# Will this change to a Trainium2 kernel pass its check?

The kernel runs 3 model parts in a row (bertb, ebf, cerebras) on the 8 cores of one Trainium2 chip. It is written with Tile and Bass and kept as a source tree under src/, which a build step joins into one file. The check builds it, runs it in the instruction-level simulator with the race detector on, and compares the outputs with a reference. The source before the change passes.

## The change

~~~diff
--- a/src/bertb/attend_order.py
+++ b/src/bertb/attend_order.py
@@ -1,7 +1,6 @@
 from src.bertb import attend, project
 from src.bertb.attend import CHUNKS, N_KEY
 from src.bertb.config import SEG0, T
-from src.common import tables
 PIECES = [(c, u, piece) for c in range(len(CHUNKS)) for u in range(len(attend.units(c))) for piece in range(3)]
 EARLY = 18
 VALUES = [(c, i) for c in range(3) for i in range(project.CHUNKS[c][1] // 128)]
@@ -26,7 +25,6 @@
     nc.tensor.wait_ge(s.act, n.act)
     nc.tensor.wait_ge(s.dve, n.dve)
     nc.tensor.wait_ge(s.pool, 12)
-    tables.load(k, tables.LOG_EXP)
     nc.scalar.wait_ge(s.pe, n.pe)
     nc.vector.wait_ge(s.pe, n.pe)
     for edge in (slice(SEG0 - 4, SEG0), slice(T, T + 8)):
--- a/src/bertb/load.py
+++ b/src/bertb/load.py
@@ -2,13 +2,13 @@
 from src.bertb.config import D, SEG0, SEGS, WIN
 from src.bertb.plan import B_DOWN, B_O, PE_OUT
 def first(k):
-    load(k, k.nc.sync, 0, ("x0", "wk"))
-    load(k, k.nc.scalar, 1, ("x1", "wk", "wq", "x3", "wv"))
+    load(k, k.nc.sync, 0, ("x1", "wk"))
+    load(k, k.nc.scalar, 1, ("x0", "wk", "wq", "x2", "wv"))
     k.nc.sync.wait_ge(k.s.dve, 1)
     for i, name in enumerate("kqv"):
         b = bass.AP(k.ins[f"bertb_b_{name}"], 0, [[192, 1], [1, 192]])
         k.nc.sync.dma_start(out=k.t["rows0"][0:1, 192 * i : 192 * i + 192], in_=b).then_inc(k.s.first["row"], 16)
-    load(k, k.nc.sync, 0, ("wq", "x2", "x4", "wv"))
+    load(k, k.nc.sync, 0, ("wq", "x3", "x4", "wv"))
 def load(k, engine, half, names):
     tiles = k.ins["bertb_x"][:, :].rearrange("(t p) d -> p t d", p=128)
     for name in names:
--- a/src/bertb/plan.py
+++ b/src/bertb/plan.py
@@ -21,6 +21,7 @@
         ("gm_bm", [120, 2, D], BF16, 70208),
         ("pm", [128, 12], F32, 73280),
         ("nm", [128, 16], BF16, 73344),
+        ("bkq", [128, 3], F32, 73376),
         ("y0a", [128, 384], BF16, 73568),
         ("y0b", [120, D], BF16, 75104),
     ]
@@ -41,7 +42,7 @@
         ("tmp1", [120, D], F32, 29952),
     ]
     return A.table(arena, A.WORK, A.END, first + over_xs + ffn)
-PE_PROJECT, PE_ATTEND, PE_VEC, PE_OUT, PE_NORM, PE_UP, PE_DOWN, PE_END = 1, 17, 20, 23, 25, 29, 53, 58
+PE_PROJECT, PE_ATTEND, PE_VEC, PE_OUT, PE_NORM, PE_UP, PE_DOWN, PE_END = 1, 18, 21, 24, 26, 30, 54, 59
 ATT = {"sc": 48, "mx": 48, "nm": 16, "rw": 16, "rc": 5, "st": 50, "ex": 50, "av": 50, "mv": 5}
 B_KQV, B_O, B_DOWN = 0, 576, 1344
 def units(ins):
--- a/src/bertb/project.py
+++ b/src/bertb/project.py
@@ -1,10 +1,12 @@
 from concourse import bass
 from src.bertb.config import HALF, HEAD, SEG0, T
 from src.bertb.plan import B_KQV, PE_ATTEND
-from src.common.mm import accumulate
-from src.common.types import ACT, ALU
+from src.common import tables
+from src.common.mm import accumulate, warm
+from src.common.tally import Tally
+from src.common.types import ACT, ALU, U32
 CHUNKS = ((0, 512), (512, 512), (1024, 256))
-SELECT = 8
+ON_ACT = (1, 3, 5, 7)
 def frames(k, n):
     nc, s, t = k.nc, k.s, k.t
     nc.gpsimd.wait_ge(s.pool, n.pool)
@@ -17,67 +19,79 @@
     for name in ("ka", "kb"):
         nc.gpsimd.memset(t[name][64:65, :], 1.0).then_inc(s.pool, 1)
     return n._replace(pool=n.pool + 8)
-def select(k, n):
-    nc, s, par = k.nc, k.s, k.t["par"]
-    rows = k.t["rows0"][0:1, B_KQV : B_KQV + 576].rearrange("p (i c) -> p i c", i=3)
-    nc.vector.wait_ge(s.first["row"], 48)
-    nc.vector.wait_ge(s.dve, n.dve)
-    for i, (w, p) in enumerate([(rows, 1)] + [(k.t["wkqv"][:, i], 128) for i in range(3)]):
-        if i:
-            nc.vector.wait_ge(s.first["w" + "kqv"[i - 1]], 32)
-        nc.vector.tensor_scalar(w[:, :, 0:64], w[:, :, 0:64], par[0:p, 1:2], None, ALU.mult).then_inc(s.dve, 1)
-        nc.vector.wait_ge(s.dve, n.dve + 2 * i + 1)
-        nc.vector.scalar_tensor_tensor(w[:, :, 0:64], w[:, :, 128:192], par[0:p, 0:1], w[:, :, 0:64], ALU.mult, ALU.add).then_inc(s.dve, 1)
-def transposes(k, n, lo, hi):
-    nc, s, t = k.nc, k.s, k.t
-    for i in range(lo, hi):
-        bank = i % 4
-        nc.tensor.wait_ge(s.first[f"x{i // 2}"], 16)
-        if i >= 4:
-            nc.tensor.wait_ge(s.act if i % 2 else s.dve, (n.act if i % 2 else n.dve) + evacs(i - 4))
-        for c in range(6):
-            op = nc.tensor.transpose(k.arena.bank16(bank, 128, 128, 128 * c), t["xs"][:, i, 128 * c : 128 * c + 128], t["ident"][:])
-        op.then_inc(s.pe, 1)
-        src = k.arena.bank16(bank, 128, 768).rearrange("p (c q) -> p c q", c=6)
-        dst = t["xT"][:, :, 128 * i : 128 * i + 128]
-        pe = n.pe + i + 2 * (i // 4) + 1
-        if i % 2:
-            nc.scalar.wait_ge(s.pe, pe)
-            nc.scalar.copy(dst, src).then_inc(s.act, 1)
-        else:
-            nc.vector.wait_ge(s.pe, pe)
-            nc.vector.tensor_copy(dst, src).then_inc(s.dve, 1)
-def evacs(i):
-    return i // 2 + 1 + 2 * (i // 4) + (SELECT if i % 2 == 0 and i >= 4 else 0)
-def chunk(k, n, c):
-    nc, s, t = k.nc, k.s, k.t
+def emit(k, n):
+    y = Tally(k, n)
+    tables.load(k, tables.LOG_EXP)
+    warm(k, 6, 5)
+    k.nc.tensor.wait_ge(k.s.pool, 4)
+    tiles = {}
+    for i in range(4):
+        tile(k, y, tiles, i)
+    heads = {"row": select(k, y, k.t["rows0"][0:1, B_KQV : B_KQV + 576].rearrange("p (i c) -> p i c", i=3), ("row", 48))}
+    heads["k"] = select(k, y, k.t["wkqv"][:, 0], ("wk", 32))
+    biases(k, y, heads["row"])
+    heads["q"] = select(k, y, k.t["wkqv"][:, 1], ("wq", 32))
+    chunk(k, y, tiles, 0, 0, heads["k"])
+    chunk(k, y, tiles, 0, 1, heads["q"])
+    for i in range(4, 10):
+        tile(k, y, tiles, i)
+    chunk(k, y, tiles, 1, 0)
+    select(k, y, k.t["wkqv"][:, 2], ("wv", 32))
+    chunk(k, y, tiles, 1, 1)
+    chunk(k, y, tiles, 2, 0)
+    chunk(k, y, tiles, 2, 1)
+    assert y.n.pe == PE_ATTEND
+    return y.n
+def select(k, y, w, arrived):
+    rows, i, _ = w.shape
+    k.nc.vector.wait_ge(k.s.first[arrived[0]], arrived[1])
+    mask = k.t["par"][0:rows, 0:1].bitcast(U32).unsqueeze(1).broadcast_to([rows, i, 64])
+    y.wait(k.nc.vector, ("dve", y.n.dve))
+    return y.up("dve", k.nc.vector.copy_predicated(w[:, :, 0:64], mask, w[:, :, 128:192]))
+def biases(k, y, row):
+    nc, t = k.nc, k.t
+    y.wait(nc.tensor, row)
+    for j in range(2):
+        op = nc.tensor.matmul(
+            k.arena.bank(7, 128, 1, j), t["rows0"][:, B_KQV + 192 * j : B_KQV + 192 * j + 128], t["ones"][:, 0:1], start=True, stop=True
+        )
+    y.wait(nc.vector, y.up("pe", op))
+    y.up("dve", nc.vector.tensor_copy(t["bkq"][:, 0:2], k.arena.bank(7, 128, 2)))
+    y.up("dve", nc.vector.tensor_scalar(t["bkq"][:, 2:3], k.arena.bank(7, 128, 1, 1), 0.125, None, ALU.mult))
+def tile(k, y, tiles, i):
+    nc, t = k.nc, k.t
+    bank = i % 4
+    nc.tensor.wait_ge(k.s.first[f"x{i // 2}"], 16)
+    if i >= 4:
+        y.wait(nc.tensor, tiles[i - 4])
+    for c in range(6):
+        op = nc.tensor.transpose(k.arena.bank16(bank, 128, 128, 128 * c), t["xs"][:, i, 128 * c : 128 * c + 128], t["ident"][:])
+    there = y.up("pe", op)
+    src = k.arena.bank16(bank, 128, 768).rearrange("p (c q) -> p c q", c=6)
+    dst = t["xT"][:, :, 128 * i : 128 * i + 128]
+    if i in ON_ACT:
+        y.wait(nc.scalar, there)
+        tiles[i] = y.up("act", nc.scalar.copy(dst, src))
+    else:
+        y.wait(nc.vector, there)
+        tiles[i] = y.up("dve", nc.vector.tensor_copy(dst, src))
+def chunk(k, y, tiles, c, j, weights=None):
+    nc, t = k.nc, k.t
     lo, size = CHUNKS[c]
-    done = min(4 * c + 4, 10)
-    for j in range(2):
-        g = 2 * c + j
-        if c == 0:
-            nc.tensor.wait_ge(s.dve, n.dve + 2 + 4 + 2 * j)
-        if j == 0:
-            nc.tensor.wait_ge(s.act, n.act + done // 2 + g)
-            nc.tensor.wait_ge(s.dve, n.dve + done // 2 + g + (SELECT if c else 0))
-        ps = k.arena.bank(4 + g % 4, 128, size)
-        accumulate(nc, ps, [(t["wkqv"][:, j, i, 0:128], t["xT"][:, i, lo : lo + size]) for i in range(6)], stop=False)
-        bias = t["rows0"][:, B_KQV + 192 * j : B_KQV + 192 * j + 128]
-        accumulate(nc, ps, [(bias, t["ones"][:, 0:size])], start=False).then_inc(s.pe, 1)
-        nc.vector.wait_ge(s.pe, n.pe + done + g + 1)
-        nc.scalar.wait_ge(s.pe, n.pe + done + g + 1)
-        a, b = (t["ka"], t["kb"]) if j == 0 else (t["qa"], t["qbn"])
-        scale = 0.125 if j else 1.0
-        nc.vector.tensor_scalar(a[0:64, lo : lo + size], ps[0:64], scale, None, ALU.mult).then_inc(s.dve, 1)
-        nc.scalar.activation(out=b[0:64, lo : lo + size], in_=ps[64:128], func=ACT.Copy, scale=scale).then_inc(s.act, 1)
-def emit(k, n):
-    k.nc.tensor.wait_ge(k.s.pool, 4)
-    for c in range(3):
-        transposes(k, n, 4 * c, min(4 * c + 4, 10))
-        if c == 0:
-            select(k, n._replace(dve=n.dve + 2))
-        chunk(k, n, c)
-    return n._replace(pe=n.pe + 16, act=n.act + 11, dve=n.dve + 11 + SELECT)
+    g = 2 * c + j
+    y.wait(nc.tensor, *[tiles[i] for i in range(lo // 128, (lo + size) // 128)], *([weights] if weights else []))
+    if g >= 4:
+        y.wait(nc.tensor, *tiles["out"][g - 4])
+    ps = k.arena.bank(4 + g % 4, 128, size)
+    there = y.up("pe", accumulate(nc, ps, [(t["wkqv"][:, j, i, 0:128], t["xT"][:, i, lo : lo + size]) for i in range(6)]))
+    y.wait(nc.vector, there)
+    y.wait(nc.scalar, there)
+    bias, a, b = t["bkq"], (t["ka"], t["qa"])[j][0:64, lo : lo + size], (t["kb"], t["qbn"])[j][0:64, lo : lo + size]
+    second = (0.125, ALU.mult) if j else (None, ALU.bypass)
+    out = [y.up("dve", nc.vector.tensor_scalar(a, ps[0:64], bias[0:64, j : j + 1], second[0], ALU.add, second[1]))]
+    scale = 0.125 if j else 1.0
+    out.append(y.up("act", nc.scalar.activation(out=b, in_=ps[64:128], func=ACT.Identity, bias=bias[64:128, 2 * j : 2 * j + 1], scale=scale)))
+    tiles.setdefault("out", []).append(out)
 def values(k, n, c, i):
     nc, s, t = k.nc, k.s, k.t
     lo, size = CHUNKS[c]
--- /dev/null
+++ b/src/common/tally.py
@@ -0,0 +1,16 @@
+class Tally:
+    def __init__(self, k, n):
+        self.s, self.n = k.s, n
+    def up(self, name, op):
+        self.n = self.n._replace(**{name: getattr(self.n, name) + 1})
+        op.then_inc(getattr(self.s, name), 1)
+        return name, getattr(self.n, name)
+    def wait(self, engine, *marks):
+        last = {}
+        for name, count in marks:
+            last[name] = max(count, last.get(name, 0))
+        for name, count in last.items():
+            engine.wait_ge(getattr(self.s, name), count)
+    def sem(self, mark):
+        return getattr(self.s, mark[0]), mark[1]
+
~~~

## Review

The change rewrites the projection stage of bertb, adds a tile bkq and moves the table load. What do lines 1 to 80 of the old src/bertb/project.py do, with their bank use, waits and counts?

~~~text
$ cat -n src/bertb/project.py | sed -n '1,80p'
1	from concourse import bass
2	from src.bertb.config import HALF, HEAD, SEG0, T
3	from src.bertb.plan import B_KQV, PE_ATTEND
4	from src.common.mm import accumulate
5	from src.common.types import ACT, ALU
6	CHUNKS = ((0, 512), (512, 512), (1024, 256))
7	SELECT = 8
8	def frames(k, n):
9	    nc, s, t = k.nc, k.s, k.t
10	    nc.gpsimd.wait_ge(s.pool, n.pool)
11	    for name in ("qa", "ka", "kb", "qb"):
12	        nc.gpsimd.memset(t[name][64:128, :], 0.0).then_inc(s.pool, 1)
13	    nc.gpsimd.wait_ge(s.pool, n.pool + 4)
14	    for head in range(2):
15	        nc.gpsimd.memset(t["vab"][:, :, head, HEAD:], 1.0).then_inc(s.pool, 1)
16	    nc.gpsimd.wait_ge(s.pool, n.pool + 6)
17	    for name in ("ka", "kb"):
18	        nc.gpsimd.memset(t[name][64:65, :], 1.0).then_inc(s.pool, 1)
19	    return n._replace(pool=n.pool + 8)
20	def select(k, n):
21	    nc, s, par = k.nc, k.s, k.t["par"]
22	    rows = k.t["rows0"][0:1, B_KQV : B_KQV + 576].rearrange("p (i c) -> p i c", i=3)
23	    nc.vector.wait_ge(s.first["row"], 48)
24	    nc.vector.wait_ge(s.dve, n.dve)
25	    for i, (w, p) in enumerate([(rows, 1)] + [(k.t["wkqv"][:, i], 128) for i in range(3)]):
26	        if i:
27	            nc.vector.wait_ge(s.first["w" + "kqv"[i - 1]], 32)
28	        nc.vector.tensor_scalar(w[:, :, 0:64], w[:, :, 0:64], par[0:p, 1:2], None, ALU.mult).then_inc(s.dve, 1)
29	        nc.vector.wait_ge(s.dve, n.dve + 2 * i + 1)
30	        nc.vector.scalar_tensor_tensor(w[:, :, 0:64], w[:, :, 128:192], par[0:p, 0:1], w[:, :, 0:64], ALU.mult, ALU.add).then_inc(s.dve, 1)
31	def transposes(k, n, lo, hi):
32	    nc, s, t = k.nc, k.s, k.t
33	    for i in range(lo, hi):
34	        bank = i % 4
35	        nc.tensor.wait_ge(s.first[f"x{i // 2}"], 16)
36	        if i >= 4:
37	            nc.tensor.wait_ge(s.act if i % 2 else s.dve, (n.act if i % 2 else n.dve) + evacs(i - 4))
38	        for c in range(6):
39	            op = nc.tensor.transpose(k.arena.bank16(bank, 128, 128, 128 * c), t["xs"][:, i, 128 * c : 128 * c + 128], t["ident"][:])
40	        op.then_inc(s.pe, 1)
41	        src = k.arena.bank16(bank, 128, 768).rearrange("p (c q) -> p c q", c=6)
42	        dst = t["xT"][:, :, 128 * i : 128 * i + 128]
43	        pe = n.pe + i + 2 * (i // 4) + 1
44	        if i % 2:
45	            nc.scalar.wait_ge(s.pe, pe)
46	            nc.scalar.copy(dst, src).then_inc(s.act, 1)
47	        else:
48	            nc.vector.wait_ge(s.pe, pe)
49	            nc.vector.tensor_copy(dst, src).then_inc(s.dve, 1)
50	def evacs(i):
51	    return i // 2 + 1 + 2 * (i // 4) + (SELECT if i % 2 == 0 and i >= 4 else 0)
52	def chunk(k, n, c):
53	    nc, s, t = k.nc, k.s, k.t
54	    lo, size = CHUNKS[c]
55	    done = min(4 * c + 4, 10)
56	    for j in range(2):
57	        g = 2 * c + j
58	        if c == 0:
59	            nc.tensor.wait_ge(s.dve, n.dve + 2 + 4 + 2 * j)
60	        if j == 0:
61	            nc.tensor.wait_ge(s.act, n.act + done // 2 + g)
62	            nc.tensor.wait_ge(s.dve, n.dve + done // 2 + g + (SELECT if c else 0))
63	        ps = k.arena.bank(4 + g % 4, 128, size)
64	        accumulate(nc, ps, [(t["wkqv"][:, j, i, 0:128], t["xT"][:, i, lo : lo + size]) for i in range(6)], stop=False)
65	        bias = t["rows0"][:, B_KQV + 192 * j : B_KQV + 192 * j + 128]
66	        accumulate(nc, ps, [(bias, t["ones"][:, 0:size])], start=False).then_inc(s.pe, 1)
67	        nc.vector.wait_ge(s.pe, n.pe + done + g + 1)
68	        nc.scalar.wait_ge(s.pe, n.pe + done + g + 1)
69	        a, b = (t["ka"], t["kb"]) if j == 0 else (t["qa"], t["qbn"])
70	        scale = 0.125 if j else 1.0
71	        nc.vector.tensor_scalar(a[0:64, lo : lo + size], ps[0:64], scale, None, ALU.mult).then_inc(s.dve, 1)
72	        nc.scalar.activation(out=b[0:64, lo : lo + size], in_=ps[64:128], func=ACT.Copy, scale=scale).then_inc(s.act, 1)
73	def emit(k, n):
74	    k.nc.tensor.wait_ge(k.s.pool, 4)
75	    for c in range(3):
76	        transposes(k, n, 4 * c, min(4 * c + 4, 10))
77	        if c == 0:
78	            select(k, n._replace(dve=n.dve + 2))
79	        chunk(k, n, c)
80	    return n._replace(pe=n.pe + 16, act=n.act + 11, dve=n.dve + 11 + SELECT)
~~~

The old lines 54 to 72 add the bias through PE with no bkq. Hazards: ACT may read bkq in chunk 0, j 0 before DVE writes it, since weights is the mark of select k, taken before biases; bank 7 reuse; bytes of bkq; mask values in par; counts of pe. Where does src/bertb/plan.py place the tiles and what size has rows0?

~~~text
$ cat -n src/bertb/plan.py | sed -n '1,75p'
1	from concourse import bass
2	from src.bertb.config import D, HALF, LOC, T, WIDE
3	from src.common import arena as A
4	from src.common.stream import Unit, by_chunks
5	from src.common.types import BF16, F32
6	PAD = T + 8
7	def tensors(arena):
8	    first = [
9	        ("xs", [128, 10, D], BF16, 0),
10	        ("xT", [128, 6, PAD], BF16, 15360),
11	        ("wkqv", [128, 3, 6, 192], BF16, 30816),
12	        ("ka", [128, T], BF16, 42336),
13	        ("kb", [128, T], BF16, 44896),
14	        ("qa", [128, T], BF16, 47456),
15	        ("qbn", [64, PAD], BF16, 50016),
16	        ("qb", [128, 8 * HALF], BF16, 52608),
17	        ("vab", [128, 10, 2, 128], BF16, 54080),
18	        ("recv", [128, 8, WIDE], BF16, 59200),
19	        ("rows0", [128, 2112], BF16, 62272),
20	        ("own", [120, 2, D], BF16, 67136),
21	        ("gm_bm", [120, 2, D], BF16, 70208),
22	        ("pm", [128, 12], F32, 73280),
23	        ("nm", [128, 16], BF16, 73344),
24	        ("y0a", [128, 384], BF16, 73568),
25	        ("y0b", [120, D], BF16, 75104),
26	    ]
27	    over_xs = [
28	        ("pt", [128, 4, 512], BF16, 0),
29	        ("mixa", [64, PAD], BF16, 4096),
30	        ("send", [128, 8, LOC], BF16, 6688),
31	        ("rinv", [64, 512], F32, 9632),
32	        ("kept", [64, 2, 480], F32, 11680),
33	    ]
34	    ffn = [
35	        ("zhat0", [128, 384], BF16, 15392),
36	        ("zhat1", [120, D], BF16, 16896),
37	        ("x1T", [128, 6, WIDE], BF16, 18432),
38	        ("hidT", [128, 24, WIDE], BF16, 20736),
39	        ("tmp0", [128, 384], F32, 15392),
40	        ("gm_bm0", [128, 2, 384], BF16, 33024),
41	        ("tmp1", [120, D], F32, 29952),
42	    ]
43	    return A.table(arena, A.WORK, A.END, first + over_xs + ffn)
44	PE_PROJECT, PE_ATTEND, PE_VEC, PE_OUT, PE_NORM, PE_UP, PE_DOWN, PE_END = 1, 17, 20, 23, 25, 29, 53, 58
45	ATT = {"sc": 48, "mx": 48, "nm": 16, "rw": 16, "rc": 5, "st": 50, "ex": 50, "av": 50, "mv": 5}
46	B_KQV, B_O, B_DOWN = 0, 576, 1344
47	def units(ins):
48	    wo, up, down = ins["bertb_w_o"], ins["bertb_w_up"], ins["bertb_w_down"]
49	    lo, hi = slice(0, 64), slice(64, 128)
50	    out = []
51	    for h in range(2):
52	        a = bass.AP(wo, 128 * h * D, [[D, 64], [192 * D, 4], [1, D]])
53	        b = bass.AP(wo, 64 * D, [[D, 64], [192 * D, 4], [1, D]])
54	        out.append(Unit(f"bertb_wo{h}", [128, 4, D], [(lo, a), (hi, b)], PE_NORM))
55	    for b in range(4):
56	        src = up[:, 768 * b : 768 * b + 768].rearrange("(k p) n -> p k n", p=128)
57	        out.append(Unit(f"bertb_up{b}", [128, 6, 768], by_chunks(src, 3), PE_UP + 6 * b + 6))
58	    for b in range(4):
59	        src = down[768 * b : 768 * b + 768, :].rearrange("(k p) n -> p k n", p=128)
60	        out.append(Unit(f"bertb_down{b}", [128, 6, D], by_chunks(src, 3), PE_DOWN + b + 2))
61	    return out
~~~

The plan places nm at 73344 with 16 BF16 columns, 32 bytes, so it ends at 73376 where bkq starts; bkq needs 12 bytes and y0a starts at 73568, so no tile of that list overlaps it. Which lines of src write or read the tile par, and with what type?

~~~text
$ grep -rnE '"par"|\bpar\b|"ones"|project\.emit|attend_order\.|project\.' src
src/ebf/norm_in.py:9:    norm.stats(nc, s, n.dve, n.pool, halves(x), t["stat"], LOC, 16, EPS, t["par"], shift=False)
src/ebf/hand.py:13:    norm.stats(nc, s, n.dve, n.pool, halves(x), t["stat"], m, 0, EPS, t["par"], shift=False)
src/ebf/mlp.py:11:    norm.stats(nc, s, n.dve, n.pool, x, t["stat"], OWN, 0, EPS, t["par"], shift=False)
src/ebf/mlp.py:47:        accumulate(nc, ps, [(t["ones"][:, 0:128], t["rows1"][:, B_DOWN + 384 * b : B_DOWN + 384 * b + 384])], start=False, stop=False)
src/ebf/project.py:47:    accumulate(nc, ps, [(t["ones"][:, 0:128], t["rows1"][:, B_V + 384 * b : B_V + 384 * b + 384])], stop=False)
src/ebf/merge.py:41:        nc.vector.tensor_scalar(t["pairT"][:, :, edge], t["pairT"][:, :, edge], t["par"][:, side : side + 1], None, ALU.mult).then_inc(s.dve, 1)
src/ebf/merge.py:51:        accumulate(nc, ps, [(t["ones"][:, 0:128], t["rows1"][:, B_MERGE + 384 * b : B_MERGE + 384 * b + 384])], start=False, stop=False)
src/ebf/gate.py:32:    ones = k.t["ones"][:, 0:128]
src/ebf/gate.py:48:    accumulate(nc, var, [(t["sq"][:, c, :], t["ones"][:, 0:1]) for c in range(12)]).then_inc(s.pe, 1)
src/ebf/gate.py:52:    nc.gpsimd.tensor_tensor(t["var_g"][:, 1:2], t["var_g"][:, 0:1], t["par"][0:LOC, 4:5], ALU.pow).then_inc(s.pool, 1)
src/ebf/gate.py:75:        nc.vector.tensor_scalar(t["uT"][:, :, edge], t["uT"][:, :, edge], t["par"][:, side : side + 1], None, ALU.mult).then_inc(s.dve, 1)
src/schedule.py:62:    n = project.frames(k, n)
src/schedule.py:63:    n = project.emit(k, n)
src/schedule.py:64:    n = project.half_of_b(k, n)
src/schedule.py:65:    n = attend_order.emit(k, n)
src/schedule.py:90:    n = ebf_project.keys_values(k, n)
src/schedule.py:91:    ebf_project.send(k, n)
src/schedule.py:96:    n = ebf_project.queries(k, n)
src/schedule.py:132:    n = cer_project.emit(k, n)
src/common/mm.py:9:        k.nc.tensor.matmul(k.arena.bank(bank, 128, 512), k.t["ident"][:], k.t["ones"][:], start=True, stop=True)
src/common/norm.py:4:def stats(nc, s, dve, pool, x, stat, m, base, eps, par, shift=True):
src/common/norm.py:10:    rstd(nc, s, dve + 3, pool, stat, m, base, eps, par)
src/common/norm.py:13:def rstd(nc, s, dve, pool, stat, m, base, eps, par):
src/common/norm.py:18:    nc.gpsimd.tensor_tensor(col(RSTD), col(VAR), par[0:m, 4:5], ALU.pow).then_inc(s.pool, 1)
src/common/consts.py:10:            ("ones", [128, 512], BF16, 512),
src/common/consts.py:13:            ("par", [128, 8], F32, 3840),
src/common/consts.py:25:    nc.vector.memset(t["ones"][:], 1.0).then_inc(s.dve, 1)
src/common/consts.py:26:    nc.vector.memset(t["par"][:, 4:5], -0.5).then_inc(s.dve, 1)
src/common/consts.py:34:    par, row, bit = t["par"], t["id_row"], t["bit"]
src/common/consts.py:42:    nc.tensor.matmul(index, t["ones"][0:1, 0:128], row[0:1, :], start=True, stop=True).then_inc(s.pe, 1)
src/common/consts.py:44:    nc.vector.tensor_copy(par[:, 0:1], index[:, 1:2]).then_inc(s.dve, 1)
src/common/consts.py:45:    nc.vector.tensor_scalar(par[:, 1:2], index[:, 1:2], -1.0, 1.0, ALU.mult, ALU.add).then_inc(s.dve, 1)
src/common/consts.py:46:    nc.vector.tensor_scalar(par[:, 2:3], index[:, 0:1], 0.5, None, ALU.is_gt).then_inc(s.dve, 1)
src/common/consts.py:47:    nc.vector.tensor_scalar(par[:, 3:4], index[:, 0:1], 6.5, None, ALU.is_lt).then_inc(s.dve, 1)
src/cerebras/mlp.py:21:    norm.rstd(nc, s, dve + 1, pool, stat, 128, base, EPS, t["par"])
src/cerebras/mlp.py:96:    bias = (t["ones"][:, 0:128], t["rows2"][:, B_DOWN : B_DOWN + COLS])
src/cerebras/project.py:32:    nc.vector.tensor_scalar(t["qb2"][:], t["qb_raw"][:, 0:128], t["par"][:, 1:2], None, ALU.mult).then_inc(s.dve, 1)
src/cerebras/project.py:34:    nc.vector.scalar_tensor_tensor(t["qb2"][:], t["qb_raw"][:, 128:256], t["par"][:, 0:1], t["qb2"][:], ALU.mult, ALU.add).then_inc(s.dve, 1)
src/cerebras/project.py:39:        accumulate(nc, ps, [(t["ones"][:, 0:128], t["rows2"][:, B_V : B_V + 256])], stop=False)
src/cerebras/plan.py:14:FROM_BEFORE = ("ident", "ones", "vec", "par", "stat", "hand_all", "rows2", "bqk2")
(60 lines in all)
~~~

project.emit is called at line 63 of schedule.py. What order does schedule.py give around line 63?

~~~text
$ cat -n src/schedule.py | sed -n '35,90p'
35	            first_loads(k)
36	            pid = nc.sync.partition_id()
37	            k.u.update(stream.place(arena, bertb_plan.units(ins) + ebf_plan.units(ins, dram["pbpad"], pid) + cer_plan.units(ins, pid)))
38	            first += [u.tensor[:] for u in k.u.values()]
39	            n = bertb(k, pid)
40	            n = ebf(k, n, pid)
41	        store(nc, tc, pid, [(outs[0][:, :], dram["y0"][:, :])])
42	        last = [x[:] for name, x in late.items() if name != "y2_all0"] + [t[name][:] for name in cer_plan.FROM_BEFORE]
43	        last += [u.tensor[:] for u in k.u.values() if u.name.startswith("cerebras")] + [arena.psum[:], dram["y1_all"][:]]
44	        with tc.tile_critical(name="cerebras", done={(d1, 1): [dram["y1"][:]], (d1, 2): [t["y2_all0"][:]], (d1, 3): last}):
45	            cerebras(k, n, pid)
46	        pairs = [(outs[2][128 * i : 128 * i + 128, :], t[f"y2_all{i}"][:]) for i in range(2)]
47	        store(nc, tc, pid, [(outs[1][:, :], dram["y1"][:, :])] + pairs)
48	def first_loads(k):
49	    consts.load_id(k.nc, k.s, k.t)
50	    load.first(k)
51	def bertb(k, pid):
52	    nc, s, t = k.nc, k.s, k.t
53	    n = consts.emit(nc, s, Counts(), k.arena, t)
54	    early = [u for u in k.u.values() if not u.after]
55	    stream.load(nc, s, early[:6])
56	    load.rows_sync(k)
57	    load.own_sync(k, pid)
58	    stream.load(nc, s, early[6:])
59	    vec.load(nc, s, k.ins, t["vec_rows"])
60	    cer_load.columns(k, pid)
61	    ebf_load.position_bias(k)
62	    n = project.frames(k, n)
63	    n = project.emit(k, n)
64	    n = project.half_of_b(k, n)
65	    n = attend_order.emit(k, n)
66	    n = ffn.pads(k, n)
67	    n = mix.send_segs(k, n)
68	    n = mix.send_rest(k, n)
69	    padded = n.pool
70	    n = ffn.zero_rows(k, n)
71	    load.late_sync(k)
72	    ebf_load.rows(k, n.pool)
73	    ffn.residual(k)
74	    n = vec.transpose(nc, s, n, k.arena, t["vec_rows"], t["ident"], t["vec"], 4)
75	    n = ffn.project(k, n, padded)
76	    stream.load(nc, s, [u for u in k.u.values() if 0 < u.after <= ebf_plan.PE_PROJECT])
77	    projected = n.pe
78	    n = norms.norm_a(k, n)
79	    exchange.grant(k, "kv_free", pe=projected)
80	    normed = n.dve
81	    n = taps.gate(k, n)
82	    n = taps.merge(k, n)
83	    before_up = n
84	    ffn.up(k, n, normed)
85	    n = ffn.down(k, before_up)
86	    n = norms.norm_m1(k, n, bertb_plan.PE_DOWN + 1)
87	    return taps.select(k, n)
88	def ebf(k, n, pid):
89	    n = norm_in.emit(k, n)
90	    n = ebf_project.keys_values(k, n)
~~~

consts.py holds ones at offset 512 as BF16 and par as F32 with eight columns. In which order does it write ones, par and rows0, and with which counts?

~~~text
$ cat -n src/common/consts.py | sed -n '1,60p'
1	from concourse import bass
2	from src.common import arena as A
3	from src.common.types import ALU, BF16, F32, U32
4	def tensors(arena):
5	    return A.table(
6	        arena, A.CONST, A.DIAG,
7	        [
8	            ("ident", [128, 128], BF16, 0),
9	            ("flip", [128, 128], BF16, 256),
10	            ("ones", [128, 512], BF16, 512),
11	            ("vec", [128, 384], F32, 1536),
12	            ("vec_rows", [128, 3, 128], BF16, 3072),
13	            ("par", [128, 8], F32, 3840),
14	            ("pid", [128, 1], U32, 3872),
15	            ("id_row", [128, 2], BF16, 3904),
16	            ("bit", [128, 1], U32, 3936),
17	            ("stat", [128, 32], F32, 3968),
18	        ],
19	    )
20	def load_id(nc, s, t):
21	    nc.sync.dma_start(out=t["pid"][0:1], in_=bass.AP(nc.partition_id_tensor, 0, [[1, 1], [1, 1]])).then_inc(s.first["pid"], 16)
22	def emit(nc, s, n, arena, t):
23	    nc.vector.memset(t["rows0"][:], 0.0).then_inc(s.dve, 1)
24	    nc.vector.memset(t["vec_rows"][:], 0.0).then_inc(s.dve, 1)
25	    nc.vector.memset(t["ones"][:], 1.0).then_inc(s.dve, 1)
26	    nc.vector.memset(t["par"][:, 4:5], -0.5).then_inc(s.dve, 1)
27	    nc.gpsimd.memset(t["ident"][:], 0.0).then_inc(s.pool, 1)
28	    nc.gpsimd.memset(t["flip"][:], 0.0).then_inc(s.pool, 1)
29	    nc.gpsimd.wait_ge(s.pool, n.pool + 2)
30	    for name, base, step, width in (("ident", 0, -1, 128), ("flip", -119, 1, 128)):
31	        nc.gpsimd.affine_select(
32	            out=t[name][:], in_=t[name][:], compare_op=ALU.not_equal, fill=1.0, base=base, pattern=[[step, width]], channel_multiplier=1
33	        ).then_inc(s.pool, 1)
34	    par, row, bit = t["par"], t["id_row"], t["bit"]
35	    nc.vector.wait_ge(s.first["pid"], 16)
36	    nc.vector.tensor_copy(row[0:1, 0:1], t["pid"][0:1]).then_inc(s.dve, 1)
37	    nc.vector.tensor_scalar(bit[0:1], t["pid"][0:1], 1, None, ALU.bitwise_and).then_inc(s.dve, 1)
38	    nc.vector.wait_ge(s.dve, n.dve + 6)
39	    nc.vector.tensor_copy(row[0:1, 1:2], bit[0:1]).then_inc(s.dve, 1)
40	    nc.tensor.wait_ge(s.dve, n.dve + 7)
41	    index = arena.bank(7, 128, 2)
42	    nc.tensor.matmul(index, t["ones"][0:1, 0:128], row[0:1, :], start=True, stop=True).then_inc(s.pe, 1)
43	    nc.vector.wait_ge(s.pe, n.pe + 1)
44	    nc.vector.tensor_copy(par[:, 0:1], index[:, 1:2]).then_inc(s.dve, 1)
45	    nc.vector.tensor_scalar(par[:, 1:2], index[:, 1:2], -1.0, 1.0, ALU.mult, ALU.add).then_inc(s.dve, 1)
46	    nc.vector.tensor_scalar(par[:, 2:3], index[:, 0:1], 0.5, None, ALU.is_gt).then_inc(s.dve, 1)
47	    nc.vector.tensor_scalar(par[:, 3:4], index[:, 0:1], 6.5, None, ALU.is_lt).then_inc(s.dve, 1)
48	    return n._replace(pe=n.pe + 1, pool=n.pool + 4, dve=n.dve + 11)
~~~

warm is in mm.py. What do mm.py's warm and accumulate do, and which waits do they take?

~~~text
$ cat -n src/common/mm.py | sed -n '1,30p'
1	def accumulate(nc, out, pairs, start=True, stop=True, after=None):
2	    for i, (lhsT, rhs) in enumerate(pairs):
3	        op = nc.tensor.matmul(out, lhsT, rhs, start=start and i == 0, stop=stop and i == len(pairs) - 1)
4	        if after and i == 0:
5	            op.wait_op(after[0], after[1], "sem-ge")
6	    return op
7	def warm(k, bank, n):
8	    for _ in range(n):
9	        k.nc.tensor.matmul(k.arena.bank(bank, 128, 512), k.t["ident"][:], k.t["ones"][:], start=True, stop=True)
10	def pair(arena, bank, m):
11	    return arena.bank(bank, m, 1024).rearrange("p (b x) -> p b x", b=2)[:, :, 0:384]
12	def halves(ap):
13	    return ap.rearrange("p (b x) -> p b x", b=2)
14	def cols(vec, first, n):
15	    return [vec[:, first + i : first + i + 1] for i in range(n)]
~~~

warm in mm.py reads ident and ones with no wait of its own, and emit calls it before the wait for pool 4, while consts.py lines 27 to 33 write ident on gpsimd. This is a second hazard. Where do the libraries describe the race detector and what it takes as order?

~~~text
$ grep -rnE 'race.?detect|RaceDetect|vector.?clock|happens.before' lib/concourse
(library or docs, not printed)
~~~

Which lines wait on pool, so that a wait of PE or ACT for ident could be found before project.emit?

~~~text
$ grep -rnE '(tensor|scalar)\.wait_ge\((k\.)?s\.(pool|dve)' src
src/ebf/norm_in.py:12:    nc.tensor.wait_ge(s.dve, n.dve + 4)
src/ebf/hand.py:19:    nc.tensor.wait_ge(s.dve, dve)
src/ebf/mlp.py:13:    nc.scalar.wait_ge(s.dve, n.dve + 4)
src/ebf/mlp.py:18:    nc.tensor.wait_ge(s.dve, dve)
src/ebf/mlp.py:30:    nc.tensor.wait_ge(s.dve, dve)
src/ebf/project.py:17:    nc.tensor.wait_ge(s.dve, n.dve - 3)
src/ebf/project.py:44:        nc.tensor.wait_ge(s.dve, n.dve + 1)
src/ebf/project.py:45:        nc.tensor.wait_ge(s.pool, n.pool)
src/ebf/merge.py:12:    nc.tensor.wait_ge(s.dve, n.dve)
src/ebf/merge.py:24:    nc.tensor.wait_ge(s.dve, n.dve + 1)
src/ebf/merge.py:45:    nc.tensor.wait_ge(s.dve, n.dve)
src/ebf/merge.py:64:    nc.tensor.wait_ge(s.pool, n.pool)
src/ebf/gate.py:21:            nc.tensor.wait_ge(s.dve, n.dve - 6)
src/ebf/gate.py:31:    k.nc.tensor.wait_ge(k.s.dve, n.dve)
src/ebf/gate.py:46:    nc.tensor.wait_ge(s.dve, n.dve + 3)
src/ebf/gate.py:57:    nc.tensor.wait_ge(s.dve, n.dve)
src/ebf/gate.py:67:    nc.scalar.wait_ge(s.dve, n.dve)
src/ebf/conv.py:8:    nc.tensor.wait_ge(s.dve, dve)
src/ebf/conv.py:21:    nc.tensor.wait_ge(s.dve, gated)
src/ebf/attend.py:69:    k.nc.scalar.wait_ge(k.s.pool, n.pool)
src/ebf/attend.py:79:            nc.tensor.wait_ge(s.dve, n.dve - 9)
src/ebf/attend.py:91:            nc.tensor.wait_ge(s.dve, n.dve + 6)
src/common/consts.py:40:    nc.tensor.wait_ge(s.dve, n.dve + 7)
src/cerebras/mlp.py:30:    nc.tensor.wait_ge(s.dve, n.dve + DVE["norm"][i] + 2)
src/cerebras/mlp.py:47:    nc.tensor.wait_ge(s.dve, n.dve + DVE["turn"][i] + ON_DVE)
src/cerebras/mlp.py:65:            nc.tensor.wait_ge(s.dve, dve + 1)
src/cerebras/mlp.py:67:            nc.tensor.wait_ge(s.dve, dve)
src/cerebras/mlp.py:94:    nc.tensor.wait_ge(s.dve, n.dve)
src/cerebras/project.py:16:    nc.tensor.wait_ge(s.dve, n.dve)
src/cerebras/project.py:35:    nc.tensor.wait_ge(s.dve, n.dve + 1)
src/cerebras/fold.py:12:    nc.tensor.wait_ge(s.dve, dve)
src/cerebras/attend.py:10:    nc.tensor.wait_ge(s.dve, n.dve)
src/cerebras/attend.py:17:        nc.scalar.wait_ge(s.dve, n.dve + u + 1)
src/cerebras/attend.py:24:        nc.tensor.wait_ge(s.dve, n.dve + 5 + 2 * u)
src/cerebras/out.py:22:        nc.scalar.wait_ge(s.dve, n.dve + i + 1)
src/bertb/attend_order.py:27:    nc.tensor.wait_ge(s.dve, n.dve)
src/bertb/attend_order.py:28:    nc.tensor.wait_ge(s.pool, 12)
src/bertb/attend_order.py:56:                    nc.tensor.wait_ge(s.pool, n.pool)
src/bertb/project.py:59:            nc.tensor.wait_ge(s.dve, n.dve + 2 + 4 + 2 * j)
src/bertb/project.py:62:            nc.tensor.wait_ge(s.dve, n.dve + done // 2 + g + (SELECT if c else 0))
(45 lines in all)
~~~

schedule.py line 35 starts the loads inside a region whose start was not printed. What do lines 1 to 35 set up before bertb, and could they order PE after gpsimd?

~~~text
$ cat -n src/schedule.py | sed -n '1,36p'
1	from contextlib import ExitStack
2	from src.bertb import attend_order, ffn, load, mix, norms, output, project
3	from src.bertb import plan as bertb_plan
4	from src.cerebras import attend as cer_attend
5	from src.cerebras import fold
6	from src.cerebras import load as cer_load
7	from src.cerebras import mlp as cer_mlp
8	from src.cerebras import out as cer_out
9	from src.cerebras import output as cer_output
10	from src.cerebras import plan as cer_plan
11	from src.cerebras import project as cer_project
12	from src.common import arena as A
13	from src.common import consts, exchange, sems, stream, vec
14	from src.common.kernel import Kernel
15	from src.common.types import BF16, Counts
16	from src.ebf import attend as ebf_attend
17	from src.ebf import gate, hand, merge, mlp, norm_in, taps
18	from src.ebf import load as ebf_load
19	from src.ebf import output as ebf_output
20	from src.ebf import plan as ebf_plan
21	from src.ebf import project as ebf_project
22	def run(tc, ins, outs):
23	    nc = tc.nc
24	    with ExitStack() as stack:
25	        arena = A.Arena(nc, stack)
26	        t = consts.tensors(arena) | bertb_plan.tensors(arena) | ebf_plan.tensors(arena)
27	        early, late = t | cer_plan.early(arena), cer_plan.tensors(arena)
28	        t = early | late
29	        shapes = {"y0": [1280, 768], "y1": [768, 768], "y1_all": [256, 768], "xpad": [264, 768], "pbpad": [12, ebf_plan.PB]}
30	        dram = {name: nc.dram_tensor(f"{name}_rows", shape, BF16) for name, shape in shapes.items()}
31	        k = Kernel(nc, sems.alloc(tc), t, {}, arena, ins, dram)
32	        d0, d1 = k.s.done
33	        first = [x[:] for x in early.values()] + [arena.psum[:]] + [dram[x][:] for x in ("y1", "y1_all", "xpad", "pbpad")]
34	        with tc.tile_critical(name="bertb_ebf", done={(d0, 1): [dram["y0"][:]], (d0, 2): first}):
35	            first_loads(k)
36	            pid = nc.sync.partition_id()
~~~

The list is cut at 40 of 45 lines; it shows no pool wait of PE ahead of warm, and the pool 4 wait that warm now precedes is project.py line 74, printed earlier. schedule.py line 34 opens a critical section around these calls. The library search pointed to race_detector.pyi from line 2. What does it say on access order through semaphores and one engine?

~~~text
$ cat -n lib/concourse/race_detector.pyi | sed -n '1,80p'
(library or docs, not printed)
~~~

The first lines of race_detector.pyi showed classes of report, but no general account of the order it accepts. Do the lines from 112 on show how it handles accesses and waits?

~~~text
$ cat -n lib/concourse/race_detector.pyi | sed -n '110,185p'
(library or docs, not printed)
~~~

Two accesses stay unordered on read lines: ident by warm, and bkq by ACT. Which error does the check report?

## Verdict

1. The change selects weights by masked copy, moves the k and q biases from PE into tile bkq, and calls warm before projection.
2. Bytes: nm starts at 73344 and takes 32, so it ends at 73376; bkq takes 12 there and y0a starts at 73568. This item is closed.
3. Counts: pe 1, plus 10 tiles, 6 chunks and 1 bias mark, gives 18, the new PE_ATTEND. This item is closed.
4. Bank 7: the bias copy on DVE precedes the copies of tiles 4 and 6 on DVE, for which chunk 1, j 1 waits, as does chunk 1, j 0 ahead of it. This item is closed.
5. ident: consts.py lines 27 to 33 write it on gpsimd. Before, PE waited for pool 4 (project.py line 74) ahead of any use. Now warm (mm.py line 9) reads ident ahead of that wait. The read and the writes are unordered.
6. bkq: chunk 0, j 0 waits on PE for tiles 0 to 3 and heads["k"], a DVE mark taken before biases. ACT then waits only for that chunk's pe mark and reads bkq[64:128, 0:1], which DVE writes after the mark of select k. No wait links them. DVE's own read follows the q select's wait.
7. Left open: acceptance of ALU.bypass and of the F32 bits 1.0 as a U32 mask.
8. Items 5 and 6 weigh most: a data race.

Forecast: data race.

## The check

~~~text
tile_stack_bertb_ebf_cerebras.py: 49 modules, 2191 lines
E   concourse.bass_interp.WorkerRaceCondition: Worker process crashed during simulation: 1 (exit code 1), 2 (exit code 1), 3 (exit code 1), 4 (exit code 1), 5 (exit code 1), 6 (exit code 1), 7 (exit code 1), 8 (exit code 1)
E   Worker 1 raised bass_rust.RaceCondition: Single-core race (core 0)
E   READ(timed_kernel/ident_94) without proper synchronization with prior op WRITE(timed_kernel/ident_94) which is Pool instruction #5, but this READ is only synchronized with Pool instructions through #4.
E   Prior Instruction I-257 :  PL Memset out=[dt.bfloat16@timed_kernel/ident_94_set:[[128, 128], [1, 128]]] mode=Const constant=0  update:S[pool]++1 layer=timed_kernel
E   Current Instruction I-359 :  PE Matmult out=[dt.float32@psum_set+3072:[[4096, 128], [1, 512]]] in=[dt.bfloat16@timed_kernel/ones_96_set:[[512, 128], [1, 512]], dt.bfloat16@timed_kernel/ident_94_set:[[128, 128], [1, 128]]] start_tensor_calc=True stop_tensor_calc=True tile_size=(128, 128) tile_position=(0, 0)  layer=timed_kernel
E   Prior WRITE AP: PhysicalAccessPattern(ap=[[128, 128], [1, 128]], offset=0, dtype=dt.bfloat16, dynamic_ap_info=None, memref='timed_kernel/ident_94', memsetref='timed_kernel/ident_94_set', shape_register=None, bass_ap=None)
E   Current READ AP: PhysicalAccessPattern(ap=[[128, 128], [1, 128]], offset=0, dtype=dt.bfloat16, dynamic_ap_info=None, memref='timed_kernel/ident_94', memsetref='timed_kernel/ident_94_set', shape_register=None, bass_ap=None)
E   Shadow view of prior WRITE:4
E   Shadow view of current READ:4
E   Prior Instruction Traceback:
E     File "test_sim_stack_bertb_ebf_cerebras.py", line 1161, in test_tile_stack_bertb_ebf_cerebras
E       _rtest()
E     File "test_sim_stack_bertb_ebf_cerebras.py", line 867, in test_tile_stack_bertb_ebf_cerebras
E       _ret = tile_stack_bertb_ebf_cerebras_kernel(tc, ins, outs)
E     File "src/main.py:15, in tile_stack_bertb_ebf_cerebras_kernel
E       schedule__run(tc, ins, outs)
E     File "src/schedule.py:39, in schedule__run
E       n = schedule__bertb(k, pid)
E     File "src/schedule.py:53, in schedule__bertb
E       n = common_consts__emit(nc, s, common_types__Counts(), k.arena, t)
E     File "src/common/consts.py:27, in common_consts__emit
E       nc.gpsimd.memset(t["ident"][:], 0.0).then_inc(s.pool, 1)
E   Current Instruction Traceback:
E     File "test_sim_stack_bertb_ebf_cerebras.py", line 1161, in test_tile_stack_bertb_ebf_cerebras
E       _rtest()
E     File "test_sim_stack_bertb_ebf_cerebras.py", line 867, in test_tile_stack_bertb_ebf_cerebras
E       _ret = tile_stack_bertb_ebf_cerebras_kernel(tc, ins, outs)
E     File "src/main.py:15, in tile_stack_bertb_ebf_cerebras_kernel
E       schedule__run(tc, ins, outs)
E     File "src/schedule.py:39, in schedule__run
E       n = schedule__bertb(k, pid)
E     File "src/schedule.py:63, in schedule__bertb
E       n = bertb_project__emit(k, n)
E     File "src/bertb/project.py:25, in bertb_project__emit
E       common_mm__warm(k, 6, 5)
E     File "src/common/mm.py:9, in common_mm__warm
E       k.nc.tensor.matmul(k.arena.bank(bank, 128, 512), k.t["ident"][:], k.t["ones"][:], start=True, stop=True)
E   caused by RuntimeError: in instruction I-359: OpDebugInfo(OpDebugInfoData { op_name: None, tensorizer_id: None, filename: Some("tile_stack_bertb_ebf_cerebras.py"), lineno: Some(53), bass_funcname: Some("common_mm__warm"), kernel_name: Some("test_tile_stack_bertb_ebf_cerebras:timed_kernel"), 
E   (The other workers' errors are in this exception's `raised`, and on stderr.)
1 failed
~~~

## Finding the cause

The run answered: a race is reported, and it names ident, written by Pool memset at consts.py line 27 and read by the warm matmul at project.py line 25. The bkq order found on read lines stays unproved by a message. Does the kernel pass with the pool wait ahead of warm and chunk 0, j 0 waiting for the bias copies?

The message names a PE matmul, I-359, that reads ident while PE is synchronized with Pool only through instruction 4; the memset of ident at consts.py line 27 is Pool instruction 5. The change put warm(k, 6, 5) ahead of the wait for pool 4 in project.emit, and mm.py line 9 reads ident. Before, that wait was the first PE step of emit. A second pair, not named by the message, likely races too: chunk 0, j 0 waits for heads["k"], a DVE mark taken before biases, so ACT reads bkq without order after its DVE writes. The mark of the last bias write, being a later count of the same semaphore, covers both the k weights and bkq.

~~~diff
--- a/src/bertb/project.py
+++ b/src/bertb/project.py
@@ -22,14 +22,14 @@
 def emit(k, n):
     y = Tally(k, n)
     tables.load(k, tables.LOG_EXP)
+    k.nc.tensor.wait_ge(k.s.pool, 4)
     warm(k, 6, 5)
-    k.nc.tensor.wait_ge(k.s.pool, 4)
     tiles = {}
     for i in range(4):
         tile(k, y, tiles, i)
     heads = {"row": select(k, y, k.t["rows0"][0:1, B_KQV : B_KQV + 576].rearrange("p (i c) -> p i c", i=3), ("row", 48))}
-    heads["k"] = select(k, y, k.t["wkqv"][:, 0], ("wk", 32))
-    biases(k, y, heads["row"])
+    select(k, y, k.t["wkqv"][:, 0], ("wk", 32))
+    heads["k"] = biases(k, y, heads["row"])
     heads["q"] = select(k, y, k.t["wkqv"][:, 1], ("wq", 32))
     chunk(k, y, tiles, 0, 0, heads["k"])
     chunk(k, y, tiles, 0, 1, heads["q"])
@@ -57,7 +57,7 @@
         )
     y.wait(nc.vector, y.up("pe", op))
     y.up("dve", nc.vector.tensor_copy(t["bkq"][:, 0:2], k.arena.bank(7, 128, 2)))
-    y.up("dve", nc.vector.tensor_scalar(t["bkq"][:, 2:3], k.arena.bank(7, 128, 1, 1), 0.125, None, ALU.mult))
+    return y.up("dve", nc.vector.tensor_scalar(t["bkq"][:, 2:3], k.arena.bank(7, 128, 1, 1), 0.125, None, ALU.mult))
 def tile(k, y, tiles, i):
     nc, t = k.nc, k.t
     bank = i % 4
~~~

The check should pass: warm reads ident after pool 4, and ACT reads bkq after the last bias write through the pe mark of chunk 0, j 0. The counts stay as they were. What is left at risk is likely only the masked copy and the bypass operation.

~~~text
tile_stack_bertb_ebf_cerebras.py: 49 modules, 2191 lines
Relative error of output 0 in the simulator: 3.541e-03
Relative error of output 1 in the simulator: 5.658e-03
Relative error of output 2 in the simulator: 6.468e-03
1 passed
~~~

The fix was run again with one part left out at a time (lines of the changed kernel):
- src/bertb/project.py:25: needed; without it: E   concourse.bass_interp.WorkerRaceCondition: Worker process crashed during simulation: 1 (exit code 1), 2 (exit code 1), 3 (exit code 1), 4 (exit code 1), 5 (exit code 1), 6 (exit code 1), 7 (exit c
- src/bertb/project.py:26: not needed, the check passes without it.
- src/bertb/project.py:31: needed; without it: E   concourse.bass_interp.WorkerRaceCondition: Worker process crashed during simulation: 1 (exit code 1), 2 (exit code 1), 3 (exit code 1), 4 (exit code 1), 5 (exit code 1), 6 (exit code 1), 7 (exit c
- src/bertb/project.py:60: needed; without it: E   concourse.bass_interp.WorkerRaceCondition: Worker process crashed during simulation: 1 (exit code 1), 2 (exit code 1), 3 (exit code 1), 4 (exit code 1), 5 (exit code 1), 6 (exit code 1), 7 (exit c

What is left of the fix, which passes:

~~~diff
--- a/src/bertb/project.py
+++ b/src/bertb/project.py
@@ -22,14 +22,15 @@
 def emit(k, n):
     y = Tally(k, n)
     tables.load(k, tables.LOG_EXP)
+    k.nc.tensor.wait_ge(k.s.pool, 4)
     warm(k, 6, 5)
     k.nc.tensor.wait_ge(k.s.pool, 4)
     tiles = {}
     for i in range(4):
         tile(k, y, tiles, i)
     heads = {"row": select(k, y, k.t["rows0"][0:1, B_KQV : B_KQV + 576].rearrange("p (i c) -> p i c", i=3), ("row", 48))}
-    heads["k"] = select(k, y, k.t["wkqv"][:, 0], ("wk", 32))
-    biases(k, y, heads["row"])
+    select(k, y, k.t["wkqv"][:, 0], ("wk", 32))
+    heads["k"] = biases(k, y, heads["row"])
     heads["q"] = select(k, y, k.t["wkqv"][:, 1], ("wq", 32))
     chunk(k, y, tiles, 0, 0, heads["k"])
     chunk(k, y, tiles, 0, 1, heads["q"])
@@ -57,7 +58,7 @@
         )
     y.wait(nc.vector, y.up("pe", op))
     y.up("dve", nc.vector.tensor_copy(t["bkq"][:, 0:2], k.arena.bank(7, 128, 2)))
-    y.up("dve", nc.vector.tensor_scalar(t["bkq"][:, 2:3], k.arena.bank(7, 128, 1, 1), 0.125, None, ALU.mult))
+    return y.up("dve", nc.vector.tensor_scalar(t["bkq"][:, 2:3], k.arena.bank(7, 128, 1, 1), 0.125, None, ALU.mult))
 def tile(k, y, tiles, i):
     nc, t = k.nc, k.t
     bank = i % 4
~~~

## Why

The changed kernel failed with a RaceCondition on ident: the warm matmul issued from src/bertb/project.py line 25 read it on PE ahead of the pool 4 wait, with no order after the Pool memset at src/common/consts.py line 27. With that wait ahead of warm and heads["k"] taken from biases, the kernel passed; leaving out line 25 of the fix gave a WorkerRaceCondition again. By the source lines a second fault concerned bkq: chunk 0, j 0 took a dve mark from before the bias copies, so nothing ordered ACT's read after them. Leaving out the part at line 31 or line 60 also gave a WorkerRaceCondition, but the printed part names no tile, so the runs do not isolate bkq. In these runs, PE reads of ident raced when placed ahead of the pool 4 wait and held behind it, as in the source before the change.

Read before the verdict: src/bertb/project.py:1-80, src/bertb/plan.py:1-75, src/schedule.py:35-90, src/common/consts.py:1-60, src/common/mm.py:1-30, src/schedule.py:1-36, lib/concourse/race_detector.pyi:1-80, lib/concourse/race_detector.pyi:110-185.
